# Will this change to a Trainium2 kernel pass its check?

The kernel runs 3 model parts in a row (tinystar, lstm, stablelm) on the 8 cores of one Trainium2 chip. It is written with Tile and Bass and kept as a source tree under src/, which a build step joins into one file. The check builds it, runs it in the instruction-level simulator with the race detector on, and compares the outputs with a reference. The source before the change passes.

## The change

~~~diff
--- a/src/duet.py
+++ b/src/duet.py
@@ -61,17 +61,14 @@
                 self.exchange.gather(sl.x[:], ls.first[:])
             if n == 3:
                 norm.power(lanes, c, sl)
-            if n == 5:
-                lanes.nc.gpsimd.memset(sl.qx[:], 0.0)
         with Section(lanes, "last_rows") as s:
             self.keys.turn(s, 32 - self.keys.next)
             self.stream.pump(s, 1)
             self.project(3)(s)
-        for px in sl.px:
-            lanes.nc.gpsimd.memset(px[:], 0.0)
         send_outputs()
         with Section(lanes, "decode") as s:
             d = attend.Decode(s, arena, c, sl)
+            d.prepare()
             for g in range(4):
                 d.scores(g)
             for g in range(4):
--- a/src/schedule.py
+++ b/src/schedule.py
@@ -38,11 +38,13 @@
     buffers = [*(t[:] for t in (*ts.kvall, *ls.xt, *ls.state, sl.x, sl.mixall, sl.y2all)), y0all[:, :, :], y1all[:, :, :]]
     vectors = lanes.dma("sl_vectors")
     with Exchange(tc, SENDS, buffers) as exchange:
-        tinystar.run(lanes, arena, c, ts, stream, exchange, ins)
-        with Section(lanes, "sl_small") as s:
-            stablelm_load.small(s, ins, sl, vectors)
-        with Section(lanes, "sl_columns") as s:
-            stablelm_load.columns(s, arena, c, sl, 4)
+        def between():
+            with Section(lanes, "sl_small") as s:
+                stablelm_load.small(s, ins, sl, vectors)
+        def before_last():
+            with Section(lanes, "sl_columns") as s:
+                stablelm_load.columns(s, arena, c, sl, 4)
+        tinystar.run(lanes, arena, c, ts, stream, exchange, ins, between, before_last)
         def send_outputs():
             exchange.gather(y0all[:, :, :], ls.y0[:])
             exchange.gather(y1all[:, :, :], ls.y1[:].rearrange("b s u -> b (s u)"))
--- a/src/stablelm/attend.py
+++ b/src/stablelm/attend.py
@@ -5,6 +5,11 @@
     def __init__(self, s, arena, c, p):
         self.s, self.nc, self.arena, self.c, self.p = s, s.lanes.nc, arena, c, p
         self.scored, self.turned, self.weighed, self.spreads, self.mixed, self.taken = ({} for _ in range(6))
+    def prepare(self):
+        s, p = self.s, self.p
+        for px in p.px:
+            s.dve.mark(self.nc.vector.memset(px[:], 0.0))
+        s.done(s.dve, *p.px)
     def scores(self, g):
         s, nc, p = self.s, self.nc, self.p
         ps = self.arena.bank(g)
--- a/src/stablelm/heads.py
+++ b/src/stablelm/heads.py
@@ -73,6 +73,7 @@
     return k
 def spread(s, arena, c, p, ready):
     nc = s.lanes.nc
+    n = s.dve.mark(nc.vector.memset(p.qx[:], 0.0))
     s.pe.wait(s.act, ready)
     for u, (lane, do) in enumerate(((s.dve, nc.vector.tensor_copy), (s.act, nc.scalar.copy))):
         ps = arena.bank16(6 + u)
@@ -81,6 +82,7 @@
             last = nc.tensor.transpose(ps[:, i * P:(i + 1) * P], p.qd[:, 2 * u + i, :], c.ident[:])
         k = s.pe.mark(last)
         lane.wait(s.pe, k)
+        lane.wait(s.dve, n)
         src = ps[:, 0:2 * P].rearrange("p (h b) -> p h b", b=BATCH)
         out = p.qx[:].rearrange("p b (h s) -> p s h b", s=2)
         for t in range(2):
--- a/src/stablelm/load.py
+++ b/src/stablelm/load.py
@@ -3,13 +3,12 @@
 from src.common.types import P, Alu
 from src.stablelm.config import BATCH, CHUNK, E, GROUPS, KT, OWN, PER
 def small(s, ins, p, lane):
-    act = s.lanes.nc.scalar
     for n, name in enumerate(("stablelm_g_a", "stablelm_b_a")):
-        s.load(lane, p.rows[n * KT:(n + 1) * KT, :], ins[name].rearrange("(r p) -> r p", p=P), engine=act)
+        s.load(lane, p.rows[n * KT:(n + 1) * KT, :], ins[name].rearrange("(r p) -> r p", p=P))
     for n, name in enumerate(("stablelm_b_q", "stablelm_b_k", "stablelm_b_v")):
-        s.load(lane, p.bias[:, n * OWN:(n + 1) * OWN], ins[name].rearrange("(o n) -> o n", o=1), engine=act)
+        s.load(lane, p.bias[:, n * OWN:(n + 1) * OWN], ins[name].rearrange("(o n) -> o n", o=1))
     for n, name in enumerate(("stablelm_cos", "stablelm_cos", "stablelm_sin", "stablelm_sin")):
-        s.load(lane, p.cs16[:, n, :], ins[name][0:1, :].partition_broadcast(P).rearrange("p o n -> p (o n)"), engine=act)
+        s.load(lane, p.cs16[:, n, :], ins[name][0:1, :].partition_broadcast(P).rearrange("p o n -> p (o n)"))
     s.done(lane, p.rows, p.bias, p.cs16)
 def columns(s, arena, c, p, bank):
     nc, n = s.lanes.nc, 2 * KT
--- a/src/tinystar/attend.py
+++ b/src/tinystar/attend.py
@@ -68,7 +68,8 @@
         s.pe.wait(s.act, self.keyed)
         s.pe.wait(s.dve, self.based[g])
         nc.tensor.matmul(ps, lhsT=p.kt[:, j, :], rhs=p.qt[:, g, first:], start=True, stop=False)
-        self.turned[g, j] = s.pe.mark(nc.tensor.matmul(ps[:, 0:P], lhsT=self.c.ident[:], rhs=p.maskt[:, j % 2, :], start=False, stop=True))
+        mask = p.maskt[:, j % 2].rearrange("p m n -> p (m n)")[:, 0:512 - first]
+        self.turned[g, j] = s.pe.mark(nc.tensor.matmul(ps, lhsT=self.c.ident[:], rhs=mask, start=False, stop=True))
         self.chunks.append(None)
     def weigh(self, g, j):
         s, p, n = self.s, self.p, 8 * g + j
--- a/src/tinystar/layers.py
+++ b/src/tinystar/layers.py
@@ -1,6 +1,6 @@
 from src.tinystar import attend, ffn, project, start
 from src.tinystar.config import E, LAYERS
-def run(lanes, arena, c, p, stream, exchange, ins):
+def run(lanes, arena, c, p, stream, exchange, ins, between, before_last):
     gap, vectors = start.run(lanes, arena, c, p, stream, ins)
     for l in range(LAYERS):
         project.run(lanes, arena, c, p, l)
@@ -11,5 +11,8 @@
         if l == 0:
             start.second_vectors(lanes, arena, c, p)
             lanes.nc.gpsimd.memset(p.qt[E:E + 1, :, :], 0.0)
+            between()
+        else:
+            before_last()
         ffn.run(lanes, arena, c, p, l, stream, ((1, 6), (1, 10))[l])
 
--- a/src/tinystar/load.py
+++ b/src/tinystar/load.py
@@ -9,8 +9,7 @@
     view = lambda name: ins[name][l, :, :].rearrange("(p k) n -> p k n", k=KT)
     return Load(p.wkv[l], (p.wkv[l][:, :, 0:E], view("tinystar_w_k")), (p.wkv[l][:, :, E:P], view("tinystar_w_v")))
 def vectors(s, ins, p, l, lane):
-    act = s.lanes.nc.scalar
-    load = lambda out, in_: s.load(lane, out, in_, engine=act)
+    load = lambda out, in_: s.load(lane, out, in_, engine=None if l else s.lanes.nc.scalar)
     for at, name in ((G_A, "g_a"), (B_A, "b_a"), (G_M, "g_m"), (B_M, "b_m")):
         load(p.vec16[l][:, at:at + KT], ins["tinystar_" + name][l, :].rearrange("(p k) -> p k", k=KT))
     load(p.vec16[l][:, B_UP:B_Q].rearrange("p (b k) -> p b k", k=KT), ins["tinystar_b_up"][l, :].rearrange("(b p k) -> p b k", p=P, k=KT))
--- a/src/tinystar/plan.py
+++ b/src/tinystar/plan.py
@@ -30,7 +30,7 @@
         self.hid = act.take("ts_hid", [P, FFN // P, P], BF16)
         const = arena.region("const", skip=2048)
         self.mask = const.take("ts_mask", [P, 2 * P], BF16)
-        self.maskt = const.take("ts_maskt", [P, 2, P], BF16)
+        self.maskt = const.take("ts_maskt", [P, 2, 4, P], BF16)
         self.rows = [const.take(f"ts_rows{l}", [1, 2 * D], BF16) for l in range(LAYERS)]
         self.vrows = [const.take(f"ts_vrows{l}", [VECTORS - B_Q, P], BF16) for l in range(LAYERS)]
         self.vec16 = [const.take(f"ts_vec16{l}", [P, B_Q], BF16) for l in range(LAYERS)]
--- a/src/tinystar/start.py
+++ b/src/tinystar/start.py
@@ -3,10 +3,11 @@
 from src.common.types import F32, P, Alu
 from src.tinystar import load
 from src.tinystar.config import E, EPS, HALF, LAYERS, NEG, ROWS
-def constants(nc, p, gap):
+def gaps(nc, gap):
     for g in range(P // ROWS):
         nc.gpsimd.iota(gap[ROWS * g:ROWS * (g + 1), :], [[-128, 2], [-1, 8], [-8, 16]], base=0, channel_multiplier=8,
                        allow_small_or_imprecise_dtypes=True)
+def rows_beyond(nc, p):
     nc.gpsimd.memset(p.qt[E:P, :, :], 0.0)
     nc.gpsimd.memset(p.kt[E:P, :, :], 0.0)
     nc.gpsimd.memset(p.kt[E:E + 1, :, :], 1.0)
@@ -22,13 +23,15 @@
         last = nc.tensor.transpose(ps[:, j * P:(j + 1) * P], p.mask[:, j * P:(j + 1) * P], c.ident[:])
     n = s.pe.mark(last)
     s.act.wait(s.pe, n)
-    s.act.mark(nc.scalar.copy(p.maskt[:].rearrange("p j n -> p (j n)"), ps))
-    s.done(s.dve, gap, p.mask, c.core)
+    s.act.mark(nc.scalar.copy(p.maskt[:, :, 0, :], ps.rearrange("p (j n) -> p j n", n=P)))
+    s.dve.mark(nc.vector.memset(p.maskt[:, :, 1:4, :], 0.0))
+    s.done(s.dve, gap, p.mask, p.maskt, c.core)
     s.done(s.act, p.maskt, arena.pairs[3])
     s.done(s.pe, arena.pairs[3])
 def run(lanes, arena, c, p, stream, ins):
     nc = lanes.nc
     gap = arena.region("act", skip=36 * 1024).take("gap", [P, 2 * P], F32)
+    gaps(nc, gap)
     tokens, vectors = lanes.dma("tokens"), [lanes.dma(f"vectors{l}") for l in range(LAYERS)]
     with Section(lanes, "start") as s:
         load.first(s, ins, c, p, tokens)
@@ -45,7 +48,7 @@
         s.done(s.dve, arena.pairs[2])
     return gap, vectors
 def later(lanes, arena, c, p, ins, gap, vectors):
-    constants(lanes.nc, p, gap)
+    rows_beyond(lanes.nc, p)
     with Section(lanes, "masks") as s:
         masks(s, arena, c, p, gap)
         load.vectors(s, ins, p, 1, vectors[1])
~~~

## Review

The diff enlarges ts_maskt in src/tinystar/plan.py from 2 x P to 2 x 4 x P columns of BF16, which moves what this plan takes from const after it. What else does this plan take from const after ts_maskt?

~~~text
$ cat -n src/tinystar/plan.py | sed -n '1,60p'
1	from src.common.stream import Slots
2	from src.common.types import BF16, F32, P
3	from src.tinystar.config import B_Q, D, E, FFN, GROUPS, JT, KT, LAYERS, VECTORS
4	class Plan:
5	    def __init__(self, arena):
6	        act = arena.region("act")
7	        self.x = [act.take(f"ts_x{h}", [P, D // 2], F32) for h in range(2)]
8	        self.kvall = [act.take("ts_kvall0", [P, 8, P], BF16)]
9	        self.wkv = [act.take("ts_wkv0", [P, KT, P], BF16)]
10	        act = arena.region("act", skip=12 * 1024)
11	        self.kvall.append(act.take("ts_kvall1", [P, 8, P], BF16))
12	        self.wkv.append(act.take("ts_wkv1", [P, KT, P], BF16))
13	        self.xn = act.take("ts_xn", [P, D], BF16)
14	        self.ht = act.take("ts_ht", [P, KT, P], BF16)
15	        self.qt = act.take("ts_qt", [P, GROUPS, 512], BF16)
16	        self.kt = act.take("ts_kt", [P, JT, P], BF16)
17	        self.kv = act.take("ts_kv", [P, P], BF16)
18	        self.vrow = act.take("ts_vrow", [P, JT, P], BF16)
19	        self.vt = act.take("ts_vt", [P, JT, E], BF16)
20	        self.st = act.take("ts_st", [P, 2, 6], F32)
21	        self.mv = act.take("ts_mv", [P, 2], F32)
22	        self.rstd = act.take("ts_rstd", [P, 1], F32)
23	        self.top = act.take("ts_top", [P, 12], BF16)
24	        self.pt = [act.take(f"ts_pt{i}", [P, 512], BF16) for i in range(4)]
25	        self.ones = act.take("ts_ones", [P, E], BF16)
26	        self.inv = act.take("ts_inv", [P, 4], F32)
27	        self.diag = act.take("ts_diag", [P, 4, P], BF16)
28	        self.wide = act.take("ts_wide", [E, 512], F32)
29	        self.mix = act.take("ts_mix", [P, KT, P], BF16)
30	        self.hid = act.take("ts_hid", [P, FFN // P, P], BF16)
31	        const = arena.region("const", skip=2048)
32	        self.mask = const.take("ts_mask", [P, 2 * P], BF16)
33	        self.maskt = const.take("ts_maskt", [P, 2, P], BF16)
34	        self.rows = [const.take(f"ts_rows{l}", [1, 2 * D], BF16) for l in range(LAYERS)]
35	        self.vrows = [const.take(f"ts_vrows{l}", [VECTORS - B_Q, P], BF16) for l in range(LAYERS)]
36	        self.vec16 = [const.take(f"ts_vec16{l}", [P, B_Q], BF16) for l in range(LAYERS)]
37	        self.vec = [const.take(f"ts_vec{l}", [P, VECTORS], F32) for l in range(LAYERS)]
38	        ring = arena.region("ring")
39	        self.slots = Slots([ring.take(f"ts_w{i}", [P, 6, D], BF16) for i in range(7)])
~~~

Lines 31-37 showed mask, maskt, rows, vrows, vec16 and vec taken in turn from const at skip 2048, so everything after maskt moves; the bounds were not shown. Hazard one is a longer const tail overlapping another plan's tiles. Where are the region sizes set?

~~~text
$ grep -rnE 'region\(|"const"|const\.take|REGIONS|def take|skip|^[A-Z_, ]+ = ' src
src/main.py:2:EIGHT = ("core_a", "core_b", "hbm")
src/tinystar/config.py:1:LAYERS = 2
src/tinystar/config.py:2:TOKENS, D, HEADS, E, FFN = 1024, 768, 12, 64, 3072
src/tinystar/config.py:3:KT = D // 128
src/tinystar/config.py:4:EPS = 1e-5
src/tinystar/config.py:5:SCALE = 0.125
src/tinystar/config.py:6:NEG = -1e30
src/tinystar/config.py:7:JT = 8
src/tinystar/config.py:8:HALF = D // 2
src/tinystar/config.py:9:GROUPS, PER = 3, 4
src/tinystar/config.py:10:ROWS = 32
src/tinystar/config.py:11:G_A, B_A, G_M, B_M, B_UP, B_Q, B_KV = 0, 6, 12, 18, 24, 48, 60
src/tinystar/config.py:12:VECTORS = 61
src/tinystar/start.py:31:    gap = arena.region("act", skip=36 * 1024).take("gap", [P, 2 * P], F32)
src/tinystar/plan.py:6:        act = arena.region("act")
src/tinystar/plan.py:10:        act = arena.region("act", skip=12 * 1024)
src/tinystar/plan.py:31:        const = arena.region("const", skip=2048)
src/tinystar/plan.py:32:        self.mask = const.take("ts_mask", [P, 2 * P], BF16)
src/tinystar/plan.py:33:        self.maskt = const.take("ts_maskt", [P, 2, P], BF16)
src/tinystar/plan.py:34:        self.rows = [const.take(f"ts_rows{l}", [1, 2 * D], BF16) for l in range(LAYERS)]
src/tinystar/plan.py:35:        self.vrows = [const.take(f"ts_vrows{l}", [VECTORS - B_Q, P], BF16) for l in range(LAYERS)]
src/tinystar/plan.py:36:        self.vec16 = [const.take(f"ts_vec16{l}", [P, B_Q], BF16) for l in range(LAYERS)]
src/tinystar/plan.py:37:        self.vec = [const.take(f"ts_vec{l}", [P, VECTORS], F32) for l in range(LAYERS)]
src/tinystar/plan.py:38:        ring = arena.region("ring")
src/tinystar/ffn.py:6:UP_BANKS = (4, 5, 0, 1, 4, 5)
src/tinystar/attend.py:4:PASS = (0, 2, 1, 3)
src/tinystar/attend.py:59:                                    stop=m == 3, skip_group_check=True)
src/tinystar/attend.py:93:        nc.tensor.matmul(out, lhsT=p.vt[:, j, :], rhs=weights[:, 0:512 - first * P], start=j == 0, stop=j == JT - 1, skip_group_check=True)
src/tinystar/attend.py:96:                                    start=j == 0 and m == 0, stop=j == JT - 1, skip_group_check=True)
src/tinystar/attend.py:113:            last = nc.tensor.matmul(ps[E:P, m * P:(m + 1) * P], lhsT=p.ones[:], rhs=p.diag[:, m, :], start=m == 0, stop=m == 3, skip_group_check=True)
src/schedule.py:18:SENDS = 2 + STEPS + STEPS + 1 + 2 + 2 + 1
src/common/arena.py:2:KB = 1024
src/common/arena.py:3:SIZES = {F32: 4, BF16: 2, U8: 1}
src/common/arena.py:4:REGIONS = {
src/common/arena.py:5:    "const": (0, 17 * KB),
src/common/arena.py:11:END = 160 * KB + 47616
src/common/arena.py:15:    def take(self, name, shape, dtype):
src/common/arena.py:31:    def region(self, name, skip=0):
src/common/arena.py:32:        start, size = REGIONS[name]
src/common/arena.py:33:        return Region(self, name, start + skip, size - skip)
(112 lines in all)
~~~

The lines gave const as offset 0 with size 17 KB at src/common/arena.py line 5, but the list stopped before the other plans. Which plans in the folders other than tinystar take const or act bytes, and at which skips?

~~~text
$ grep -rnE '\.region\(' src
src/tinystar/start.py:31:    gap = arena.region("act", skip=36 * 1024).take("gap", [P, 2 * P], F32)
src/tinystar/plan.py:6:        act = arena.region("act")
src/tinystar/plan.py:10:        act = arena.region("act", skip=12 * 1024)
src/tinystar/plan.py:31:        const = arena.region("const", skip=2048)
src/tinystar/plan.py:38:        ring = arena.region("ring")
src/common/consts.py:7:        region = arena.region("const")
src/common/consts.py:12:        scratch = arena.region("ring")
src/lstm/plan.py:5:        early = arena.region("act", skip=3072)
src/lstm/plan.py:7:        act = arena.region("act", skip=12 * 1024)
src/lstm/plan.py:19:        self.y0 = arena.region("act", skip=46080).take("y0", [P, FT * P], BF16)
src/lstm/plan.py:20:        const = arena.region("const", skip=11 * 1024)
src/lstm/plan.py:24:        self.w_in = arena.region("ring").take("ls_w_in", [P, KT, 4 * P], BF16)
src/lstm/plan.py:25:        self.w_back = arena.region("ring", skip=9 * 1024).take("ls_w_back", [P, KT, 4 * P], BF16)
src/lstm/plan.py:26:        self.h0 = [arena.region("ring", skip=(8 + 9 * i) * 1024).take(f"ls_h0{i}", [SEQS, HID // 2], BF16) for i in range(2)]
src/lstm/plan.py:27:        late = arena.region("ring", skip=62 * 1024)
src/stablelm/plan.py:7:        const = arena.region("const", skip=14 * KB + 512)
src/stablelm/plan.py:16:        raw = arena.region("raw")
src/stablelm/plan.py:18:        self.w.append(arena.region("ring", skip=54 * KB).take("sl_wv", [P, KT, OWN], BF16))
src/stablelm/plan.py:19:        self.w_o = arena.region("ring", skip=9 * KB).take("sl_w_o", [P, KT, OWN], BF16)
src/stablelm/plan.py:20:        keys = arena.region("keys")
src/stablelm/plan.py:22:        self.values = [arena.region(name, skip=skip).take(f"sl_v{i}", [P, CHUNK, RUN], BF16) for i, (name, skip) in enumerate(VALUES)]
src/stablelm/plan.py:23:        early = arena.region("act")
src/stablelm/plan.py:30:        early = arena.region("act", skip=3 * KB)
src/stablelm/plan.py:35:        self.xn = arena.region("act", skip=43904).take("sl_xn", [P, HALF], BF16)
src/stablelm/plan.py:36:        late = arena.region("act", skip=12 * KB)
src/stablelm/plan.py:41:        self.ht = arena.region("act", skip=26112).take("sl_ht", [P, KT, P], BF16)
src/stablelm/plan.py:42:        late = arena.region("act", skip=26112)
~~~

The grep placed REGIONS and take in src/common/arena.py. Whether take rounds sizes decides the offsets of the moved tiles. How does take compute the address and what does it refuse?

~~~text
$ cat -n src/common/arena.py | sed -n '1,60p'
1	from src.common.types import BF16, F32, P, U8
2	KB = 1024
3	SIZES = {F32: 4, BF16: 2, U8: 1}
4	REGIONS = {
5	    "const": (0, 17 * KB),
6	    "act": (17 * KB, 47616),
7	    "ring": (17 * KB + 47616, 63 * KB),
8	    "raw": (80 * KB + 47616, 16 * KB),
9	    "keys": (96 * KB + 47616, 64 * KB),
10	}
11	END = 160 * KB + 47616
12	class Region:
13	    def __init__(self, arena, name, start, size):
14	        self.arena, self.name, self.at, self.end = arena, name, start, start + size
15	    def take(self, name, shape, dtype):
16	        size = SIZES[dtype]
17	        for n in shape[1:]:
18	            size *= n
19	        at = self.at
20	        self.at += -(-size // 32) * 32
21	        assert self.at <= self.end, f"{name} ends {self.at - self.end} bytes behind region {self.name}"
22	        return self.arena.place(name, shape, dtype, at)
23	class Arena:
24	    def __init__(self, nc):
25	        self.nc = nc
26	        self.base = -(-nc.sbuf_base // 32) * 32
27	        self.slab = nc.alloc_sbuf_tensor("arena", [P, END + 32], U8)
28	        self.pairs = [nc.alloc_psum_tensor(f"banks{2 * i}{2 * i + 1}", [P, 1024], F32) for i in range(4)]
29	    def place(self, name, shape, dtype, at):
30	        return self.nc.alloc_sbuf_tensor_at(name, list(shape), dtype, offset=self.base + at)
31	    def region(self, name, skip=0):
32	        start, size = REGIONS[name]
33	        return Region(self, name, start + skip, size - skip)
34	    def bank(self, i, n=1):
35	        first = i % 2 * 512
36	        return self.pairs[i // 2][:, first:first + 512 * n]
37	    def bank16(self, i, n=1):
38	        return self.bank(i, n).bitcast(BF16)
~~~

With 32-byte rounding, maskt spans 2560 to 4608, rows end at 10752, vrows at 11008 and 11264, if D is 768 and VECTORS minus B_Q is 13. vec16 then starts at 11264 and vec1 ends at 11968; src/lstm/plan.py line 20 also takes const from 11 KB, which is 11264. Which lstm tiles lie there?

~~~text
$ cat -n src/lstm/plan.py | sed -n '1,40p'
1	from src.common.types import BF16, F32, P
2	from src.lstm.config import FT, HID, KT, PER, SEQS, STEPS
3	class Plan:
4	    def __init__(self, arena):
5	        early = arena.region("act", skip=3072)
6	        self.xt = [early.take(f"ls_xt{n}", [P, 8, FT * PER], BF16) for n in range(STEPS)]
7	        act = arena.region("act", skip=12 * 1024)
8	        self.state = [act.take(f"ls_state{i}", [P, 2, KT, SEQS], BF16) for i in range(4)]
9	        self.h0t = act.take("ls_h0t", [P, KT, SEQS], BF16)
10	        self.xs = [act.take(f"ls_xs{i}", [P, 2, FT, SEQS], BF16) for i in range(4)]
11	        self.xown = act.take("ls_xown", [P, STEPS, SEQS], BF16)
12	        self.send = [act.take(f"ls_send{i}", [P, SEQS], BF16) for i in range(2)]
13	        self.cell = [act.take(f"ls_cell{i}", [P, SEQS], F32) for i in range(2)]
14	        self.gate = act.take("ls_gate", [P, 4, SEQS], F32)
15	        self.prod = act.take("ls_prod", [P, 2, SEQS], F32)
16	        self.xsend = act.take("ls_xsend", [P, STEPS, FT, PER], BF16)
17	        self.yt = act.take("ls_yt", [P, 2, SEQS], BF16)
18	        self.y1 = act.take("ls_y1", [SEQS, STEPS, P], BF16)
19	        self.y0 = arena.region("act", skip=46080).take("y0", [P, FT * P], BF16)
20	        const = arena.region("const", skip=11 * 1024)
21	        self.w_own = const.take("ls_w_own", [P, KT, P], BF16)
22	        self.b_in = const.take("ls_b_in", [1, 4 * P], BF16)
23	        self.b_own = const.take("ls_b_own", [P, 1], F32)
24	        self.w_in = arena.region("ring").take("ls_w_in", [P, KT, 4 * P], BF16)
25	        self.w_back = arena.region("ring", skip=9 * 1024).take("ls_w_back", [P, KT, 4 * P], BF16)
26	        self.h0 = [arena.region("ring", skip=(8 + 9 * i) * 1024).take(f"ls_h0{i}", [SEQS, HID // 2], BF16) for i in range(2)]
27	        late = arena.region("ring", skip=62 * 1024)
28	        self.c0 = late.take("ls_c0", [SEQS, P], BF16)
29	        self.b_row = late.take("ls_b_row", [1, P], BF16)
30	        self.first = late.take("ls_first", [P, P], BF16)
~~~

Line 21 puts ls_w_own at 11264, so the moved vec16 and vec tiles of tinystar start on its first byte and end 704 bytes into it at 11968; the other moved tiles end before it. Where is w_own written and read, and where are vec16, vec, vrows and rows written and read?

~~~text
$ grep -rnE 'w_own|\.vec16|\.vec\b|vrows|\.rows\b|maskt' src
src/duet.py:78:                d.rows(g)
src/tinystar/start.py:25:    s.act.mark(nc.scalar.copy(p.maskt[:].rearrange("p j n -> p (j n)"), ps))
src/tinystar/start.py:27:    s.done(s.act, p.maskt, arena.pairs[3])
src/tinystar/project.py:6:    vec = p.vec[l]
src/tinystar/project.py:28:    s.dve.mark(s.lanes.nc.vector.tensor_scalar(p.kv[:], out, p.vec[l][:, B_KV:B_KV + 1], None, Alu.add))
src/tinystar/project.py:39:            src, bias = out[rows].rearrange("p (m i) -> p m i", i=ROWS), p.vec[l][rows, B_Q + h:B_Q + h + 1]
src/tinystar/project.py:48:    s.done(s.dve, p.qt, p.vec[l])
src/tinystar/project.py:49:    s.done(s.act, p.qt, p.vec[l])
src/tinystar/plan.py:33:        self.maskt = const.take("ts_maskt", [P, 2, P], BF16)
src/tinystar/plan.py:34:        self.rows = [const.take(f"ts_rows{l}", [1, 2 * D], BF16) for l in range(LAYERS)]
src/tinystar/plan.py:35:        self.vrows = [const.take(f"ts_vrows{l}", [VECTORS - B_Q, P], BF16) for l in range(LAYERS)]
src/tinystar/plan.py:36:        self.vec16 = [const.take(f"ts_vec16{l}", [P, B_Q], BF16) for l in range(LAYERS)]
src/tinystar/plan.py:37:        self.vec = [const.take(f"ts_vec{l}", [P, VECTORS], F32) for l in range(LAYERS)]
src/tinystar/ffn.py:15:        bias = p.rows[l][:, row + cols.start:row + cols.stop]
src/tinystar/ffn.py:40:                                                bias=p.vec[l][:, B_UP + t:B_UP + t + 1]))
src/tinystar/ffn.py:51:        s.done(s.pe, p.mix, p.rows[l], c.ones, pairs[1])
src/tinystar/ffn.py:60:        s.done(s.act, p.ht, p.hid, p.vec[l], pairs[0], pairs[2], pairs[3])
src/tinystar/ffn.py:65:        s.done(s.pe, p.hid, p.rows[l], pairs[1], c.ident, c.ones)
src/tinystar/ffn.py:67:        s.done(s.dve, p.ht, p.vec[l], pairs[1], pairs[3], *p.x)
src/tinystar/attend.py:71:        self.turned[g, j] = s.pe.mark(nc.tensor.matmul(ps[:, 0:P], lhsT=self.c.ident[:], rhs=p.maskt[:, j % 2, :], start=False, stop=True))
src/tinystar/attend.py:130:        s.done(s.pe, p.qt, p.kt, p.kvall[self.l], p.vrow, p.vt, p.top, p.mask, p.maskt, self.c.ident, *p.pt, b01, b23, b45, b67)
src/tinystar/load.py:15:        load(p.vec16[l][:, at:at + KT], ins["tinystar_" + name][l, :].rearrange("(p k) -> p k", k=KT))
src/tinystar/load.py:16:    load(p.vec16[l][:, B_UP:B_Q].rearrange("p (b k) -> p b k", k=KT), ins["tinystar_b_up"][l, :].rearrange("(b p k) -> p b k", p=P, k=KT))
src/tinystar/load.py:20:        load(p.vrows[l][0:HEADS, cols], heads)
src/tinystar/load.py:21:        load(p.vrows[l][HEADS:HEADS + 1, cols], ins["tinystar_" + name][l:l + 1, :])
src/tinystar/load.py:23:        load(p.rows[l][0:1, h * D:(h + 1) * D], ins["tinystar_" + name][l:l + 1, :])
src/tinystar/load.py:24:    s.done(lane, p.vrows[l], p.rows[l], p.vec16[l])
src/tinystar/load.py:30:    k = s.pe.mark(nc.tensor.transpose(ps, p.vrows[l][:], c.ident[0:n, 0:n]))
src/tinystar/load.py:31:    s.done(s.pe, p.vrows[l])
src/tinystar/load.py:33:    s.dve.mark(nc.vector.tensor_copy(p.vec[l][:, 0:B_Q], p.vec16[l][:]))
src/tinystar/load.py:35:    s.dve.mark(nc.vector.tensor_scalar(p.vec[l][:, B_Q:B_KV], ps[:, 0:HEADS], SCALE, None, Alu.mult))
src/tinystar/load.py:36:    s.dve.mark(nc.vector.tensor_copy(p.vec[l][:, B_KV:B_KV + 1], ps[:, HEADS:n]))
src/tinystar/load.py:37:    s.done(s.dve, p.vec[l], p.vec16[l])
src/lstm/project.py:12:        last = nc.tensor.matmul(ps, lhsT=p.w_own[:, k, :], rhs=p.state[i][:, :, k, :], start=k == 0, stop=k == KT - 1)
src/lstm/project.py:24:    s.done(s.pe, p.w_own, p.state[i], p.yt, c.ident, arena.pairs[bank // 2])
src/lstm/plan.py:21:        self.w_own = const.take("ls_w_own", [P, KT, P], BF16)
src/lstm/load.py:15:    w_own = own(c.pid, ins["lstm_w_o"].rearrange("(k p) (c u) -> p c k u", p=P, c=8)).rearrange("p c k u -> p (c k) u")
src/lstm/load.py:18:            Load(p.b_row, (p.b_row[:], b_row)), b_in, Load(p.w_own, (p.w_own[:], w_own))]
src/stablelm/plan.py:8:        self.rows = const.take("sl_rows", [2 * KT, P], BF16)
src/stablelm/plan.py:9:        self.vec = const.take("sl_vec", [P, 2 * KT], F32)
(48 lines in all)
~~~

The list showed w_own as a stream Load at src/lstm/load.py line 18, and p.vec[l] read at src/tinystar/ffn.py line 40 and listed in the done calls of lines 60 and 67. Hazard: w_own arrives over vec before that read. When does ffn pump the stream relative to its vec reads?

~~~text
$ cat -n src/tinystar/ffn.py | sed -n '1,72p'
1	from src.common import norm
2	from src.common.order import Section
3	from src.common.types import P, Act, Alu
4	from src.tinystar.config import B_M, B_UP, D, EPS, FFN, G_M, HALF, KT
5	from src.tinystar.project import normed
6	UP_BANKS = (4, 5, 0, 1, 4, 5)
7	def residual(s, arena, c, p, l, lhs, weights, row, ready):
8	    nc, n = s.lanes.nc, 6 * len(weights)
9	    for h in range(2):
10	        cols, out = slice(h * HALF, (h + 1) * HALF), arena.bank(2 + h)[:, 0:HALF]
11	        for k in range(n):
12	            ready(k)
13	            s.arrived(s.pe, weights[k // 6])
14	            nc.tensor.matmul(out, lhsT=lhs[:, k, :], rhs=weights[k // 6][:, k % 6, cols], start=k == 0, stop=False)
15	        bias = p.rows[l][:, row + cols.start:row + cols.stop]
16	        m = s.pe.mark(nc.tensor.matmul(out, lhsT=c.ones[:, 0:P], rhs=bias, start=False, stop=True))
17	        s.dve.wait(s.pe, m)
18	        s.dve.mark(nc.vector.tensor_tensor(p.x[h][:], p.x[h][:], out, Alu.add))
19	        s.dve.wait_self()
20	        s.dve.mark(nc.vector.bn_stats(p.st[:, h, :], p.x[h][:]))
21	def up(s, arena, p, l, weights, tiles):
22	    nc, groups = s.lanes.nc, []
23	    for g, bank in enumerate(UP_BANKS):
24	        if g >= 4:
25	            s.pe.wait(s.act, groups[g - 4])
26	        for i in range(4):
27	            t = 4 * g + i
28	            w = weights[t // 6][:, :, t % 6::6]
29	            for k in range(KT):
30	                s.pe.wait(*tiles[k])
31	                last = nc.tensor.matmul(arena.bank(bank)[:, i * P:(i + 1) * P], lhsT=w[:, k, :], rhs=p.ht[:, k, :], start=k == 0, stop=k == KT - 1)
32	            if i == 3 or t % 6 == 5:
33	                n = s.pe.mark(last)
34	            if t % 6 == 5:
35	                p.slots.free(s, weights[t // 6])
36	        s.act.wait(s.pe, n)
37	        for i in range(4):
38	            t = 4 * g + i
39	            n = s.act.mark(nc.scalar.activation(p.hid[:, t, :], arena.bank(bank)[:, i * P:(i + 1) * P], Act.Gelu_apprx_tanh,
40	                                                bias=p.vec[l][:, B_UP + t:B_UP + t + 1]))
41	        groups.append(n)
42	    return groups
43	def run(lanes, arena, c, p, l, stream, loads):
44	    pairs = arena.pairs
45	    with Section(lanes, f"out{l}") as s:
46	        w_o = p.slots.take()
47	        residual(s, arena, c, p, l, p.mix, [w_o], 0, lambda k: None)
48	        p.slots.free(s, w_o)
49	        stream.pump(s, loads[0])
50	        norm.finish_stats(s, p, EPS)
51	        s.done(s.pe, p.mix, p.rows[l], c.ones, pairs[1])
52	        s.done(s.dve, pairs[1], *p.x)
53	    norm.power(lanes, c, p)
54	    with Section(lanes, f"ffn{l}") as s:
55	        tiles = normed(s, arena, c, p, l, G_M, B_M)
56	        s.done(s.dve, p.mv, p.xn)
57	        ups = [p.slots.take() for _ in range(4)]
58	        groups = up(s, arena, p, l, ups, tiles)
59	        s.done(s.pe, p.ht, p.xn, pairs[0], pairs[2], pairs[3])
60	        s.done(s.act, p.ht, p.hid, p.vec[l], pairs[0], pairs[2], pairs[3])
61	        stream.pump(s, loads[1])
62	        downs = [p.slots.take() for _ in range(4)]
63	        residual(s, arena, c, p, l, p.hid, downs, D, lambda k: s.pe.wait(s.act, groups[k // 4]))
64	        p.slots.free(s, *downs)
65	        s.done(s.pe, p.hid, p.rows[l], pairs[1], c.ident, c.ones)
66	        norm.finish_stats(s, p, EPS)
67	        s.done(s.dve, p.ht, p.vec[l], pairs[1], pairs[3], *p.x)
~~~

Hazard continued: w_own is queued as a Load in src/lstm/load.py, and whether it waits for the last vec reader depends on the stream and on Section. How do Load and pump in src/common order a write against the earlier reads of other tiles at those bytes?

~~~text
$ grep -rnE . src/common/stream.py
1:RING = 10
2:class Load:
3:    def __init__(self, tensor, *copies):
4:        self.tensor, self.copies, self.names = tensor, copies, [tensor.name]
5:    def over(self, *tensors):
6:        self.names += [t.name for t in tensors]
7:        return self
8:class Slots:
9:    def __init__(self, tensors):
10:        self.tensors, self.put, self.got = tensors, 0, 0
11:    def free(self, s, *tensors):
12:        s.done(s.pe, *tensors)
13:        for t in tensors:
14:            s.give(t.name, s.pe)
15:    def load(self, view):
16:        self.put += 1
17:        t = self.tensors[(self.put - 1) % len(self.tensors)]
18:        return Load(t, (t[:], view))
19:    def halves(self, low, high):
20:        load = self.load(low)
21:        half = load.tensor.shape[0] // 2
22:        return Load(load.tensor, (load.tensor[0:half], low), (load.tensor[half:], high))
23:    def take(self):
24:        self.got += 1
25:        return self.tensors[(self.got - 1) % len(self.tensors)]
26:class Stream:
27:    def __init__(self, lanes):
28:        self.lanes = lanes
29:        self.rings = [lanes.dma(f"ring{i}") for i in range(RING)]
30:        self.loads, self.sent = [], 0
31:    def add(self, loads):
32:        self.loads += loads
33:    def pump(self, s, n=1):
34:        for load in self.loads[self.sent:self.sent + n]:
35:            lane = self.rings[self.sent % RING]
36:            s.sp.wait(lane, lane.n)
37:            s.claim(s.sp, *load.names)
38:            for out, in_ in load.copies:
39:                s.load(lane, out, in_)
40:            s.done(lane, load.tensor)
(42 lines in all)
~~~

Within the section, the ordering of w_own is set where the stream's load list is built and pumped; src/schedule.py creates stream and passes it to tinystar. In which position does the lstm list come?

~~~text
$ cat -n src/schedule.py | sed -n '1,75p'
1	from src.common.arena import Arena
2	from src.common.consts import Consts
3	from src.common.exchange import Exchange
4	from src.common.order import Lanes, Section
5	from src.common.stream import Stream
6	from src.common.types import BF16, P
7	from src.duet import Duet
8	from src.lstm import load as lstm_load
9	from src.lstm.config import SEQS, STEPS
10	from src.lstm.plan import Plan as LstmPlan
11	from src.stablelm import load as stablelm_load
12	from src.stablelm.keys import Keys
13	from src.stablelm.plan import Plan as StablelmPlan
14	from src.tinystar import layers as tinystar
15	from src.tinystar import load as tinystar_load
16	from src.tinystar.config import D
17	from src.tinystar.plan import Plan as TinystarPlan
18	SENDS = 2 + STEPS + STEPS + 1 + 2 + 2 + 1
19	def all_loads(ins, c, ts, ls, sl):
20	    first, second = tinystar_load.loads(ins, ts, 0), tinystar_load.loads(ins, ts, 1)
21	    keys = stablelm_load.cache(sl.keys, ins["stablelm_k_past"])
22	    values = stablelm_load.cache(sl.values, ins["stablelm_v_past"])
23	    w_q, w_k, w_v, w_o = stablelm_load.weights(ins, sl)
24	    slots = ts.slots.tensors
25	    w_back, w_in, h0a, h0b, c0, *rest = lstm_load.loads(ins, c, ls)
26	    start = [w_v.over(slots[6]), w_in.over(slots[0]), w_back.over(slots[1]), h0a.over(slots[0]), h0b.over(slots[1]), c0.over(slots[6]), *rest]
27	    return [*first, *second[:3], *keys[:2], *second[3:9], w_q, w_k, *second[9:], *start, *keys[2:], *values, w_o]
28	def run(tc, ins, outs):
29	    nc = tc.nc
30	    arena, lanes = Arena(nc), Lanes(tc)
31	    ts, ls, sl = TinystarPlan(arena), LstmPlan(arena), StablelmPlan(arena)
32	    y0all = nc.dram_tensor("y0all", [P, 8, D], BF16)
33	    y1all = nc.dram_tensor("y1all", [SEQS, 8, STEPS * P], BF16)
34	    c = Consts(lanes, arena)
35	    stream = Stream(lanes)
36	    stream.add(all_loads(ins, c, ts, ls, sl))
37	    keys = Keys(lanes, arena, c, sl)
38	    buffers = [*(t[:] for t in (*ts.kvall, *ls.xt, *ls.state, sl.x, sl.mixall, sl.y2all)), y0all[:, :, :], y1all[:, :, :]]
39	    vectors = lanes.dma("sl_vectors")
40	    with Exchange(tc, SENDS, buffers) as exchange:
41	        tinystar.run(lanes, arena, c, ts, stream, exchange, ins)
42	        with Section(lanes, "sl_small") as s:
43	            stablelm_load.small(s, ins, sl, vectors)
44	        with Section(lanes, "sl_columns") as s:
45	            stablelm_load.columns(s, arena, c, sl, 4)
46	        def send_outputs():
47	            exchange.gather(y0all[:, :, :], ls.y0[:])
48	            exchange.gather(y1all[:, :, :], ls.y1[:].rearrange("b s u -> b (s u)"))
49	            nc.sync.dma_start(out=outs[0].rearrange("(i c) d -> i c d", c=8), in_=y0all[:, :, :])
50	            for n in range(STEPS):
51	                rows = outs[1][n * SEQS:(n + 1) * SEQS, :].rearrange("b (r u) -> b r u", u=P)
52	                nc.sync.dma_start(out=rows, in_=y1all[:, :, n * P:(n + 1) * P])
53	        Duet(lanes, arena, c, ls, sl, keys, stream, exchange).run(ts.x, send_outputs)
54	    nc.sync.dma_start(out=outs[2][:, :], in_=sl.y2all[:].rearrange("b r n -> b (r n)"))
~~~

src/tinystar/ffn.py lines 39 and 40 read vec on ACT; w_own is last in its list, behind w_in over slots[0] in src/schedule.py line 26, while line 64 of ffn.py frees the downs once, after residual. What do claim, give, load, done and Section in src/common/order.py make SP or other engines wait for?

~~~text
$ cat -n src/common/order.py | sed -n '1,80p'
1	class Lane:
2	    def __init__(self, engine, sem):
3	        self.engine, self.sem, self.n, self.seen = engine, sem, 0, {}
4	    def mark(self, inst, by=1):
5	        inst.then_inc(self.sem, by)
6	        self.n += by
7	        return self.n
8	    def wait(self, other, n):
9	        if n > self.seen.get(other, 0):
10	            self.engine.wait_ge(other.sem, n)
11	            self.seen[other] = n
12	    def wait_self(self):
13	        self.wait(self, self.n)
14	class Lanes:
15	    def __init__(self, tc):
16	        nc = tc.nc
17	        self.tc, self.nc = tc, nc
18	        self.pe = Lane(nc.tensor, tc.alloc_semaphore("lane_pe"))
19	        self.act = Lane(nc.scalar, tc.alloc_semaphore("lane_act"))
20	        self.dve = Lane(nc.vector, tc.alloc_semaphore("lane_dve"))
21	        self.pool = Lane(nc.gpsimd, tc.alloc_semaphore("lane_pool"))
22	        self.sp = Lane(nc.sync, None)
23	        self.dmas = []
24	    def dma(self, name):
25	        lane = Lane(None, self.tc.alloc_semaphore(name))
26	        self.dmas.append(lane)
27	        return lane
28	class Section:
29	    def __init__(self, lanes, name):
30	        self.lanes, self.name, self.keys, self.credits, self.arrivals = lanes, name, {}, {}, {}
31	        self.pe, self.act, self.dve, self.pool, self.sp = lanes.pe, lanes.act, lanes.dve, lanes.pool, lanes.sp
32	    def _all(self):
33	        return [self.pe, self.act, self.dve, self.pool, self.sp, *self.lanes.dmas]
34	    def __enter__(self):
35	        for lane in self._all():
36	            lane.n, lane.seen = 0, {}
37	        self.guard = self.lanes.tc.tile_critical(name=self.name, done=self.keys)
38	        self.guard.__enter__()
39	        return self
40	    def done(self, lane, *tensors, at=None):
41	        self.keys.setdefault((lane.sem, lane.n if at is None else at), []).extend(t[:] for t in tensors)
42	    def give(self, what, lane, n=None):
43	        self.credits.setdefault(what, []).append((lane, lane.n if n is None else n))
44	    def claim(self, lane, *what):
45	        for one in what:
46	            for other, n in self.credits.pop(one, ()):
47	                lane.wait(other, n)
48	    def arrived(self, lane, tensor):
49	        if tensor.name in self.arrivals:
50	            lane.wait(*self.arrivals[tensor.name])
51	    def load(self, lane, out, in_, *tensors, engine=None):
52	        n = lane.mark((engine or self.lanes.nc.sync).dma_start(out=out, in_=in_), 16)
53	        if tensors:
54	            self.done(lane, *tensors)
55	        return n
56	    def __exit__(self, *args):
57	        if args[0] is None:
58	            for lane in self._all():
59	                if lane.n:
60	                    self.keys.setdefault((lane.sem, lane.n), [])
61	        return self.guard.__exit__(*args)
~~~

src/common/order.py lines 34 to 47 showed that claim waits for credits given in the same section under the same tensor names, so ls_w_own waits for no vec reader by name. What remains is whether ffn1 pumps w_own, and behind which slots. How many loads does each tinystar list hold and each pump send?

~~~text
$ grep -rnE 'pump\(|slots\.(load|take|free|halves)|Load\(|def loads|return \[|\.give\(|\.claim\(' src
src/duet.py:12:    def pump(self, n):
src/duet.py:13:        return lambda s: self.stream.pump(s, n)
src/duet.py:20:        return lambda s: s.give(("inputs", n // 2), s.dve, cell.by_step(s, s.dve, self.ls, n // 2, n % 2))
src/duet.py:42:            (self.second_drive, self.own_inputs(0), self.turn(2), self.by_step(2), self.by_step(3), self.pump(1)),
src/duet.py:43:            (self.own_inputs(1), self.drive(1, range(4)), self.turn(2), self.pump(2)),
src/duet.py:44:            (self.project(0), self.first_rows, self.turn(2), self.by_step(4), self.pump(1)),
src/duet.py:45:            (self.by_step(5), self.own_inputs(2), self.drive(2, range(4)), self.statistics, self.turn(2), self.pump(1)),
src/duet.py:46:            (self.turned, self.by_step(6), self.turn(2), self.pump(1)),
src/duet.py:47:            (self.by_step(7), self.own_inputs(3), self.drive(3, range(4)), self.qkv(0), self.pump(1)),
src/duet.py:48:            (self.qkv(1), self.project(1), self.turn(1), self.pump(2)),
src/duet.py:49:            (self.spread, self.project(2), self.turn(2), self.pump(2)),
src/duet.py:56:            self.stream.pump(s, 3)
src/duet.py:68:            self.stream.pump(s, 1)
src/tinystar/start.py:35:        stream.pump(s, 2)
src/tinystar/project.py:46:    p.slots.free(s, w)
src/tinystar/project.py:57:        queries(s, arena, p, l, p.slots.take(), tiles)
src/tinystar/ffn.py:35:                p.slots.free(s, weights[t // 6])
src/tinystar/ffn.py:46:        w_o = p.slots.take()
src/tinystar/ffn.py:48:        p.slots.free(s, w_o)
src/tinystar/ffn.py:49:        stream.pump(s, loads[0])
src/tinystar/ffn.py:57:        ups = [p.slots.take() for _ in range(4)]
src/tinystar/ffn.py:61:        stream.pump(s, loads[1])
src/tinystar/ffn.py:62:        downs = [p.slots.take() for _ in range(4)]
src/tinystar/ffn.py:64:        p.slots.free(s, *downs)
src/tinystar/attend.py:139:        stream.pump(s, loads)
src/tinystar/load.py:10:    return Load(p.wkv[l], (p.wkv[l][:, :, 0:E], view("tinystar_w_k")), (p.wkv[l][:, :, E:P], view("tinystar_w_v")))
src/tinystar/load.py:43:    loads = [p.slots.load(view("tinystar_w_q")), p.slots.halves(w_o[0], w_o[1])]
src/tinystar/load.py:44:    return loads + [p.slots.load(up[:, :, b * D:(b + 1) * D]) for b in range(4)] + [p.slots.load(down[b]) for b in range(4)]
src/tinystar/load.py:45:def loads(ins, p, l):
src/tinystar/load.py:46:    return [key_value_weights(ins, p, l), *blocks(ins, p, l)]
src/schedule.py:27:    return [*first, *second[:3], *keys[:2], *second[3:9], w_q, w_k, *second[9:], *start, *keys[2:], *values, w_o]
src/common/norm.py:18:    s.claim(s.pe, bank)
src/common/stream.py:14:            s.give(t.name, s.pe)
src/common/stream.py:18:        return Load(t, (t[:], view))
src/common/stream.py:22:        return Load(load.tensor, (load.tensor[0:half], low), (load.tensor[half:], high))
src/common/stream.py:33:    def pump(self, s, n=1):
src/common/stream.py:37:            s.claim(s.sp, *load.names)
src/common/order.py:33:        return [self.pe, self.act, self.dve, self.pool, self.sp, *self.lanes.dmas]
src/lstm/project.py:10:    s.claim(s.pe, bank)
src/lstm/project.py:23:    s.give(bank, s.act, s.act.mark(nc.scalar.copy(p.y1[:, 2 * i:2 * i + 2, :].rearrange("p t u -> p (t u)"), ps)))
(63 lines in all)
~~~

Each tinystar list holds 11 loads (src/tinystar/load.py lines 43 to 46), and SP sends 2 at start.py line 35; ffn.py sends 1 and 6, then 1 and 10. The counts at attend.py line 139 are not printed. How many loads does layers.py give each attend, and so is w_own among the ten at ffn.py line 61 of layer 1?

~~~text
$ cat -n src/tinystar/layers.py | sed -n '1,16p'
1	from src.tinystar import attend, ffn, project, start
2	from src.tinystar.config import E, LAYERS
3	def run(lanes, arena, c, p, stream, exchange, ins):
4	    gap, vectors = start.run(lanes, arena, c, p, stream, ins)
5	    for l in range(LAYERS):
6	        project.run(lanes, arena, c, p, l)
7	        exchange.gather(p.kvall[l][:], p.kv[:])
8	        if l == 0:
9	            start.later(lanes, arena, c, p, ins, gap, vectors)
10	        attend.run(lanes, arena, c, p, l, stream, (7, 8)[l])
11	        if l == 0:
12	            start.second_vectors(lanes, arena, c, p)
13	            lanes.nc.gpsimd.memset(p.qt[E:E + 1, :, :], 0.0)
14	        ffn.run(lanes, arena, c, p, l, stream, ((1, 6), (1, 10))[l])
~~~

Attends send 7 and 8 loads, so 2+7+1+6+8+1 = 25 precede ffn1's ten. Positions 26 to 35 begin with the last load of second, then w_v, w_in, w_back, h0a, h0b, c0 and rest, whose last entry is w_own; it is among the ten unless rest exceeds three, and the unread lines of src/lstm/load.py leave that likely. Does the run report a race between the w_own DMA and ACT's vec reads?

## Verdict

1. ts_maskt grows from 512 to 2048 bytes per partition. With 32-byte rounding, mask starts at 2048, maskt at 2560, rows at 4608, vrows at 10752, vec16 at 11264, vec0 at 11456 and vec1 at 11712, ending at 11968. ls_w_own starts at 11264 (src/lstm/plan.py:20-21). Before, vec1 ended at 10432, so nothing was shared.
2. 25 loads precede the ten of ffn.py:61 in layer 1: 2+7+1+6+8+1. The ten start at the last load of second, followed by w_v, and likely include w_own, last of the lstm list.
3. claim waits for credits given under a load's own names. w_own has no over(), and each of ten loads uses another ring, so neither adds a wait on ACT.
4. SP stands behind w_v, w_in and w_back, over slots 6, 0 and 1. With ten takes per layer these are ups[1] to ups[3]; the credits are PE marks (ffn.py:33-35).
5. After the last PE mark, ACT still runs Gelu for t = 20 to 23 with bias from vec1 columns 44 to 47, bytes 11888 to 11904. The w_own DMA has no wait for them in the body of ffn1. This should fire as a race.
6. Still open, weighed lower: px and qx memsets on DVE, sl_columns on bank 4 before ffn1, vectors on the SP queue. rows_beyond stays directly before masks. The early iota of gap at act 36 KB shares bytes with hid, first written in ffn0, after masks.

Forecast: data race.

## The check

~~~text
tile_stack_tinystar_lstm_stablelm.py: 32 modules, 1447 lines
E   concourse.bass_interp.WorkerRaceCondition: Worker process crashed during simulation: 1 (exit code 1), 2 (exit code 1), 3 (exit code 1), 4 (exit code 1), 5 (exit code 1), 6 (exit code 1), 7 (exit code 1), 8 (exit code 1)
E   Worker 1 raised bass_rust.RaceCondition: Single-core race (core 0)
E   WRITE(timed_kernel/ls_w_own_166) without proper synchronization with prior op READ(timed_kernel/ts_vec1_130) which is Activation instruction #133, but this WRITE is only synchronized with Activation instructions through #132. The current op is SDMA packets on HWDGE queue of SP (qSPDynamicHW) engines 0,1,2,3,4,5,6,7,8,9,10,11,12,13,14,15 (#69 on engine 0).
E   Prior Instruction I-1849 : ACT Activation wait:S[lane_pe]>=178 out=[dt.bfloat16@timed_kernel/ts_hid_120_set+1024:[[3072, 128], [1, 128]]] in=[dt.float32@banks01_set:[[1024, 128], [1, 128]], dt.float32@timed_kernel/ts_vec1_130_set+32:[[61, 128], [1, 1]], 1, 0] func=ActivationFunctionType.Gelu_apprx_tanh  update:S[lane_act]++1 layer=timed_kernel
E   Current Instruction I-1964 :  SP DMACopy wait:S[Pool_88]>=12 out=[dt.bfloat16@timed_kernel/ls_w_own_166_set:[[1024, 128], [128, 8], [1, 128]], R64[SP_bcreg0_lo:SP_bcreg0_hi]] in=[dt.bfloat16@lstm_w_o_set:R[SP_tmp_5239][[1024, 128], [131072, 8], [1, 128]], R64[SP_bcreg0_lo:SP_bcreg0_hi]] queue=qSPDynamicHW mode=Copy oob_is_err=True cce_op=AluOpType.bypass single_packet=False ant_dge_precooked=True  update:S[ring4]+=16 layer=timed_kernel
E   Prior READ AP: PhysicalAccessPattern(ap=[[61, 128], [1, 1]], offset=32, dtype=dt.float32, dynamic_ap_info=None, memref='timed_kernel/ts_vec1_130', memsetref='timed_kernel/ts_vec1_130_set', shape_register=None, bass_ap=None)
E   Current WRITE AP: PhysicalAccessPattern(ap=[[1024, 128], [128, 8], [1, 128]], offset=0, dtype=dt.bfloat16, dynamic_ap_info=None, memref='timed_kernel/ls_w_own_166', memsetref='timed_kernel/ls_w_own_166_set', shape_register=None, bass_ap=None)
E   Shadow view of prior READ:891
E   Shadow view of current WRITE:1017
E   Prior Instruction Traceback:
E     File "test_sim_stack_tinystar_lstm_stablelm.py", line 1161, in test_tile_stack_tinystar_lstm_stablelm
E       _rtest()
E     File "test_sim_stack_tinystar_lstm_stablelm.py", line 867, in test_tile_stack_tinystar_lstm_stablelm
E       _ret = tile_stack_tinystar_lstm_stablelm_kernel(tc, ins, outs)
E     File "src/main.py:9, in tile_stack_tinystar_lstm_stablelm_kernel
E       schedule__run(tc, ins, outs)
E     File "src/schedule.py:47, in schedule__run
E       tinystar_layers__run(lanes, arena, c, ts, stream, exchange, ins, between, before_last)
E     File "src/tinystar/layers.py:17, in tinystar_layers__run
E       tinystar_ffn__run(lanes, arena, c, p, l, stream, ((1, 6), (1, 10))[l])
E     File "src/tinystar/ffn.py:58, in tinystar_ffn__run
E       groups = tinystar_ffn__up(s, arena, p, l, ups, tiles)
E     File "src/tinystar/ffn.py:39, in tinystar_ffn__up
E       n = s.act.mark(nc.scalar.activation(p.hid[:, t, :], arena.bank(bank)[:, i * common_types__P:(i + 1) * common_types__P], common_types__Act.Gelu_apprx_tanh,
E   Current Instruction Traceback:
E     File "test_sim_stack_tinystar_lstm_stablelm.py", line 1161, in test_tile_stack_tinystar_lstm_stablelm
E       _rtest()
E     File "test_sim_stack_tinystar_lstm_stablelm.py", line 867, in test_tile_stack_tinystar_lstm_stablelm
E       _ret = tile_stack_tinystar_lstm_stablelm_kernel(tc, ins, outs)
E     File "src/main.py:9, in tile_stack_tinystar_lstm_stablelm_kernel
E       schedule__run(tc, ins, outs)
E     File "src/schedule.py:47, in schedule__run
E       tinystar_layers__run(lanes, arena, c, ts, stream, exchange, ins, between, before_last)
E     File "src/tinystar/layers.py:17, in tinystar_layers__run
E       tinystar_ffn__run(lanes, arena, c, p, l, stream, ((1, 6), (1, 10))[l])
E     File "src/tinystar/ffn.py:61, in tinystar_ffn__run
E       stream.pump(s, loads[1])
E     File "src/common/stream.py:39, in pump
E       s.load(lane, out, in_)
E     File "src/common/order.py:52, in load
E       n = lane.mark((engine or self.lanes.nc.sync).dma_start(out=out, in_=in_), 16)
E   caused by RuntimeError: in instruction I-1964: OpDebugInfo(OpDebugInfoData { op_name: None, tensorizer_id: None, filename: Some("tile_stack_tinystar_lstm_stablelm.py"), lineno: Some(101), bass_funcname: Some("common_order__Section.load"), kernel_name: Some("test_tile_stack_tinystar_lstm_stablelm:timed_kernel"), 
E   (The other workers' errors are in this exception's `raised`, and on stderr.)
1 failed
~~~

## Finding the cause

The run reported the race: the w_own DMA on SP against the Gelu reading vec1 at column 32 on ACT. Placing vec ahead of vrows and vec16 would end vec1 at 10752 + 512 = 11264 and leave vrows and vec16 under w_own. In which functions of src/tinystar/load.py are vrows and vec16 read last, and by which engines?

~~~text
$ cat -n src/tinystar/load.py | sed -n '1,48p'
1	import concourse.bass as bass
2	from src.common.stream import Load
3	from src.common.types import P, Alu
4	from src.tinystar.config import B_A, B_KV, B_M, B_Q, B_UP, D, E, G_A, G_M, HEADS, KT, SCALE
5	def first(s, ins, c, p, lane):
6	    view = ins["tinystar_x"].rearrange("(i c) d -> i c d", c=8)[:, bass.ds(c.pid, 1), :]
7	    return s.load(lane, p.xn[:], view.rearrange("i c d -> i (c d)"), p.xn)
8	def key_value_weights(ins, p, l):
9	    view = lambda name: ins[name][l, :, :].rearrange("(p k) n -> p k n", k=KT)
10	    return Load(p.wkv[l], (p.wkv[l][:, :, 0:E], view("tinystar_w_k")), (p.wkv[l][:, :, E:P], view("tinystar_w_v")))
11	def vectors(s, ins, p, l, lane):
12	    load = lambda out, in_: s.load(lane, out, in_, engine=None if l else s.lanes.nc.scalar)
13	    for at, name in ((G_A, "g_a"), (B_A, "b_a"), (G_M, "g_m"), (B_M, "b_m")):
14	        load(p.vec16[l][:, at:at + KT], ins["tinystar_" + name][l, :].rearrange("(p k) -> p k", k=KT))
15	    load(p.vec16[l][:, B_UP:B_Q].rearrange("p (b k) -> p b k", k=KT), ins["tinystar_b_up"][l, :].rearrange("(b p k) -> p b k", p=P, k=KT))
16	    heads = ins["tinystar_b_q"][l, :].rearrange("(h e) -> h e", e=E)
17	    for h, name in enumerate(("b_k", "b_v")):
18	        cols = slice(h * E, (h + 1) * E)
19	        load(p.vrows[l][0:HEADS, cols], heads)
20	        load(p.vrows[l][HEADS:HEADS + 1, cols], ins["tinystar_" + name][l:l + 1, :])
21	    for h, name in enumerate(("b_o", "b_down")):
22	        load(p.rows[l][0:1, h * D:(h + 1) * D], ins["tinystar_" + name][l:l + 1, :])
23	    s.done(lane, p.vrows[l], p.rows[l], p.vec16[l])
24	def vector_columns(s, arena, c, p, l, bank, lane):
25	    nc = s.lanes.nc
26	    n = HEADS + 1
27	    ps = arena.bank16(bank)[:, 0:n]
28	    s.pe.wait(lane, lane.n)
29	    k = s.pe.mark(nc.tensor.transpose(ps, p.vrows[l][:], c.ident[0:n, 0:n]))
30	    s.done(s.pe, p.vrows[l])
31	    s.dve.wait(lane, lane.n)
32	    s.dve.mark(nc.vector.tensor_copy(p.vec[l][:, 0:B_Q], p.vec16[l][:]))
33	    s.dve.wait(s.pe, k)
34	    s.dve.mark(nc.vector.tensor_scalar(p.vec[l][:, B_Q:B_KV], ps[:, 0:HEADS], SCALE, None, Alu.mult))
35	    s.dve.mark(nc.vector.tensor_copy(p.vec[l][:, B_KV:B_KV + 1], ps[:, HEADS:n]))
36	    s.done(s.dve, p.vec[l], p.vec16[l])
37	def blocks(ins, p, l):
38	    view = lambda name: ins[name][l, :, :].rearrange("(p k) n -> p k n", k=KT)
39	    up = view("tinystar_w_up")
40	    down = ins["tinystar_w_down"][l, :, :].rearrange("(b p k) n -> b p k n", p=P, k=KT)
41	    w_o = ins["tinystar_w_o"][l, :, :].rearrange("(u k e) n -> u e k n", u=2, e=E)
42	    loads = [p.slots.load(view("tinystar_w_q")), p.slots.halves(w_o[0], w_o[1])]
43	    return loads + [p.slots.load(up[:, :, b * D:(b + 1) * D]) for b in range(4)] + [p.slots.load(down[b]) for b in range(4)]
44	def loads(ins, p, l):
45	    return [key_value_weights(ins, p, l), *blocks(ins, p, l)]
~~~

Lines 29 and 32 of src/tinystar/load.py show PE transposing vrows and DVE copying vec16; start.second_vectors is called in src/tinystar/layers.py before ffn0. The w_own write must follow that DVE copy. Does normed, which ffn1 runs ahead of up, put a DVE step in front of the PE work that SP waits for?

~~~text
$ cat -n src/tinystar/project.py | sed -n '1,32p'
1	from src.common import norm
2	from src.common.order import Section
3	from src.common.types import P, Act, Alu
4	from src.tinystar.config import B_A, B_KV, B_Q, D, E, G_A, HALF, HEADS, KT, PER, ROWS, SCALE
5	def normed(s, arena, c, p, l, gain, bias):
6	    vec = p.vec[l]
7	    ready = norm.centre(s, p.xn[:, 0:HALF], p.x[0][:], p)
8	    ready = norm.centre(s, p.xn[:, HALF:D], p.x[1][:], p)
9	    tiles = []
10	    for h, lane in enumerate((s.dve, s.act)):
11	        ps = arena.bank16(6 + h)
12	        n = norm.turn(s, c, 6 + h, ps, [p.xn[:, k::KT] for k in range(3 * h, 3 * h + 3)], ready)
13	        lane.wait(s.pe, n)
14	        for i in range(3):
15	            k = 3 * h + i
16	            out = norm.scale(s, lane, p.ht[:, k, :], ps[:, i * P:(i + 1) * P], vec[:, gain + k:gain + k + 1], vec[:, bias + k:bias + k + 1])
17	            tiles.append((lane, out))
18	    return tiles
19	def chain(s, out, weights, p, tiles):
20	    for k in range(KT):
21	        s.pe.wait(*tiles[k])
22	        last = s.lanes.nc.tensor.matmul(out, lhsT=weights(k), rhs=p.ht[:, k, :], start=k == 0, stop=k == KT - 1)
23	    return s.pe.mark(last)
24	def keys_values(s, arena, p, l, tiles):
25	    out = arena.bank(0)[:, 0:P]
26	    n = chain(s, out, lambda k: p.wkv[l][:, k, :], p, tiles)
27	    s.dve.wait(s.pe, n)
28	    s.dve.mark(s.lanes.nc.vector.tensor_scalar(p.kv[:], out, p.vec[l][:, B_KV:B_KV + 1], None, Alu.add))
29	    s.done(s.dve, p.kv, arena.pairs[0])
30	    s.done(s.pe, p.wkv[l], arena.pairs[0])
31	def queries(s, arena, p, l, w, tiles):
32	    nc = s.lanes.nc
~~~

Open is where vec16 and vrows of layer 1 are used for the last time. The rest of src/tinystar/start.py holds second_vectors, which the diff's hunk leaves unprinted. Does it call vector_columns for layer 1, in a section that ends before ffn1?

~~~text
$ cat -n src/tinystar/start.py | sed -n '28,65p'
28	    s.done(s.dve, gap, p.mask, p.maskt, c.core)
29	    s.done(s.act, p.maskt, arena.pairs[3])
30	    s.done(s.pe, arena.pairs[3])
31	def run(lanes, arena, c, p, stream, ins):
32	    nc = lanes.nc
33	    gap = arena.region("act", skip=36 * 1024).take("gap", [P, 2 * P], F32)
34	    gaps(nc, gap)
35	    tokens, vectors = lanes.dma("tokens"), [lanes.dma(f"vectors{l}") for l in range(LAYERS)]
36	    with Section(lanes, "start") as s:
37	        load.first(s, ins, c, p, tokens)
38	        stream.pump(s, 2)
39	        load.vectors(s, ins, p, 0, vectors[0])
40	        s.dve.wait(tokens, tokens.n)
41	        for h in range(2):
42	            s.dve.mark(nc.vector.tensor_copy(p.x[h][:], p.xn[:, h * HALF:(h + 1) * HALF]))
43	        s.dve.wait_self()
44	        norm.stats(s, [x[:] for x in p.x], p, EPS)
45	        s.done(s.dve, p.xn, *p.x)
46	        load.vector_columns(s, arena, c, p, 0, 4, vectors[0])
47	        s.done(s.pe, arena.pairs[2], c.ident)
48	        s.done(s.dve, arena.pairs[2])
49	    return gap, vectors
50	def later(lanes, arena, c, p, ins, gap, vectors):
51	    rows_beyond(lanes.nc, p)
52	    with Section(lanes, "masks") as s:
53	        masks(s, arena, c, p, gap)
54	        load.vectors(s, ins, p, 1, vectors[1])
55	        s.done(s.pe, p.mask, c.ident)
56	def second_vectors(lanes, arena, c, p):
57	    with Section(lanes, "vectors") as s:
58	        load.vector_columns(s, arena, c, p, 1, 5, Arrived())
59	        s.done(s.pe, arena.pairs[2], c.ident)
60	        s.done(s.dve, arena.pairs[2])
61	class Arrived:
62	    n = 0
~~~

src/tinystar/start.py lines 56 to 60 put the last use of vrows and vec16 of layer 1 in section vectors, ahead of ffn1, and src/tinystar/project.py lines 12 to 17 make DVE's ht tiles, for which PE waits at src/tinystar/ffn.py line 30 before the products for which SP waits. Does the check pass once vec is placed before vrows and vec16, out of the bytes of w_own?

The message names the SP DMA into ls_w_own (I-1964, sent from src/common/stream.py:39 for src/tinystar/ffn.py:61) against the ACT Gelu at ffn.py:39, which reads ts_vec1 at column 32, t = 8. The diff's 2 x 4 x P maskt in src/tinystar/plan.py:33 adds 1536 bytes, so vec1 lies at 11712 to 11968, inside w_own from 11264 (src/lstm/plan.py:20-21). SP waits for the PE marks of ups. At g = 5 PE itself has waited for groups[1], t up to 7, so the Gelu calls from t = 8 on are unordered against the DMA. With vec ahead of vrows and vec16, vec0 lies at 10752 and vec1 ends at 11264. Then w_own covers, of these tiles, only vrows and vec16, last read in sections start (layer 0) and vectors (layer 1), whose PE and DVE work precedes the PE marks of ffn1.

~~~diff
--- a/src/tinystar/plan.py
+++ b/src/tinystar/plan.py
@@ -32,9 +32,9 @@
         self.mask = const.take("ts_mask", [P, 2 * P], BF16)
         self.maskt = const.take("ts_maskt", [P, 2, 4, P], BF16)
         self.rows = [const.take(f"ts_rows{l}", [1, 2 * D], BF16) for l in range(LAYERS)]
+        self.vec = [const.take(f"ts_vec{l}", [P, VECTORS], F32) for l in range(LAYERS)]
         self.vrows = [const.take(f"ts_vrows{l}", [VECTORS - B_Q, P], BF16) for l in range(LAYERS)]
         self.vec16 = [const.take(f"ts_vec16{l}", [P, B_Q], BF16) for l in range(LAYERS)]
-        self.vec = [const.take(f"ts_vec{l}", [P, VECTORS], F32) for l in range(LAYERS)]
         ring = arena.region("ring")
         self.slots = Slots([ring.take(f"ts_w{i}", [P, 6, D], BF16) for i in range(7)])
 
~~~

The race between ls_w_own and ts_vec1 should disappear, since they no longer share bytes, and the write of ls_w_own over vrows and vec16 is ordered through the PE marks. The check likely passes; the px, qx and sl_columns moves were not followed to their ends and remain the uncertain part.

~~~text
tile_stack_tinystar_lstm_stablelm.py: 32 modules, 1447 lines
Relative error of output 0 in the simulator: 4.693e-03
Relative error of output 1 in the simulator: 4.932e-03
Relative error of output 2 in the simulator: 6.082e-03
1 passed
~~~

The fix was run again with one part left out at a time (lines of the changed kernel):
- src/tinystar/plan.py:35: needed; without it: E   AttributeError: 'tinystar_plan__Plan' object has no attribute 'vec'
- src/tinystar/plan.py:37: needed; without it: E   concourse.bass_interp.WorkerRaceCondition: Worker process crashed during simulation: 1 (exit code 1), 2 (exit code 1), 3 (exit code 1), 4 (exit code 1), 5 (exit code 1), 6 (exit code 1), 7 (exit c

## Why

The larger ts_maskt in src/tinystar/plan.py moves ts_vec1 in const to bytes 11712 to 11968, inside ls_w_own, which starts at 11264 (src/lstm/plan.py:20-21). In section ffn1, SP sends w_own (ffn.py:61); its load carries only its own name, so claim finds no credit for it. The credits of loads ahead are PE marks, and PE's last ACT wait before the final one covers t up to 7. The run raised RaceCondition for this write against ACT Gelu #133, t = 8, ordered only through #132. With vec ahead of vrows and vec16, vec1 ends at 11264 and the check passed. The runs do not isolate what orders w_own behind vrows and vec16.

Here w_own raced with vec1, read in the same section from shared bytes, and held over vrows and vec16, last read in earlier sections, or over no tinystar tile.

Read before the verdict: src/tinystar/plan.py:1-60, src/common/arena.py:1-60, src/lstm/plan.py:1-40, src/tinystar/ffn.py:1-72, src/schedule.py:1-75, src/common/order.py:1-80, src/tinystar/layers.py:1-16.
